# Will this change to a Trainium2 kernel pass its check?

The kernel runs 4 model parts in a row (aimv2, gmlpb, mamba370, rnnt) on the 8 cores of one Trainium2 chip. It is written with Tile and Bass and kept as a source tree under src/, which a build step joins into one file. The check builds it, runs it in the instruction-level simulator with the race detector on, and compares the outputs with a reference. The source before the change passes.

## The change

~~~diff
--- a/src/aimv2/attend.py
+++ b/src/aimv2/attend.py
@@ -1,7 +1,7 @@
 from src.aimv2.config import FREE, ROWS, TOKENS, WIDTHS
 from src.common import tokens
 from src.common.env import ACT, ALU, AXIS_X, BF16, F32
-from src.common.section import flips, product
+from src.common.pe import flips, product
 PARTS = ((0, 4), (4, 10))
 SPARE = slice(1280, 1408)
 SENT = {3: (0, 0), 5: (4, 0), 7: (6, 1), 9: (8, 1)}
--- a/src/aimv2/back.py
+++ b/src/aimv2/back.py
@@ -2,7 +2,9 @@
 from src.aimv2.weights import WIDE
 from src.common.env import ACT, ALU, BF16, F32
 from src.common.filler import Filler
-from src.common.section import Section, flips, product
+from src.common.norms import rstd_wide
+from src.common.pe import flips, product
+from src.common.section import Section
 from src.common.tokens import AB, OWN
 from src.common.warm import warm
 HEAD = ((0, AB), (AB, OWN))
@@ -14,7 +16,7 @@
         self.rstd = env.tile("a.rstd", [128, OWN], F32)
         self.sqs = [env.tile("a.sq", [128, OWN], BF16) for _ in range(3)]
     def part(self, sec, part, late, gate=None):
-        env, w, mix, xo, ones, eps = self.env, self.env["a.wo"], self.env[f"a.mixr{part}"], self.env["a.xoT"], self.env["c.ones"], self.env["c.eps"]
+        env, w, mix, xo, ones = self.env, self.env["a.wo"], self.env[f"a.mixr{part}"], self.env["a.xoT"], self.env["c.ones"]
         lo, hi = HEAD[part]
         own, x1, rstd, sqs, cell, g = slice(lo, hi), self.x1, self.rstd, self.sqs, sec.cell, env["a.vec"]["g_m"]
         crstd, cx1, csq = sec.part(rstd), sec.parts(x1, K), [cell(t) for t in sqs]
@@ -35,8 +37,7 @@
                 step()
         total(K - 2)
         total(K - 1)
-        sec.do("act", [css, cell(eps)], [crstd], "activation", out=rstd[:, own], in_=ss, func=ACT.Ln, scale=1.0 / DIM, bias=eps[:, 0:1])
-        sec.do("act", [], [crstd], "activation", out=rstd[:, own], in_=rstd[:, own], func=ACT.Exp, scale=-0.5)
+        rstd_wide(env, sec, rstd[:, own], ss, DIM, css, crstd)
         def normed(j):
             sec.do("dve", [cx1[j], crstd, cell(env["a.cols"])], [cell(self.h2[j])], "scalar_tensor_tensor", out=self.h2[j][:, own], in0=x1[:, j, own], scalar=g[:, j : j + 1], in1=rstd[:, own], op0=ALU.mult, op1=ALU.mult)
         return [lambda j=j: normed(j) for j in range(K)]
--- a/src/aimv2/embed.py
+++ b/src/aimv2/embed.py
@@ -2,7 +2,7 @@
 from src.common import tokens
 from src.common.env import BF16
 from src.common.exchange import Exchange
-from src.common.section import flips
+from src.common.pe import flips
 from src.common.vectors import Columns, rows_of
 def columns(env):
     g = env.keep("a.ga", [128, K], BF16)
--- a/src/aimv2/front.py
+++ b/src/aimv2/front.py
@@ -1,8 +1,10 @@
 from src.aimv2.attend import Attend
 from src.aimv2.config import DIM, FREE, K, ROWS, SCALE, TOKENS, WIDTHS
-from src.common.env import ACT, ALU, BF16, EPS, F32
+from src.common.env import ACT, ALU, BF16, F32
 from src.common.filler import Filler
-from src.common.section import Section, flips, product
+from src.common.norms import rstd_column
+from src.common.pe import flips, product
+from src.common.section import Section
 WARM = 40
 class Front(Attend):
     def __init__(self, env):
@@ -22,15 +24,13 @@
         self.css, self.crstd = [c(self.ss) for _ in range(ROWS)], [c(self.rstd) for _ in range(ROWS)]
         self.ch = [c(self.h) for _ in range(ROWS)]
         self.cws = sec.parts(self.w, K)
-        self.half = sec.cell(self.env["c.minus_half"])
     def warm(self):
         ones, ps = self.env["c.ones"], self.t[1][:, 0:128]
         self.sec.pe([self.sec.cell(ones)], [self.ct[1]], [("matmul", (ps,), dict(lhsT=ones[:], rhs=ones[:], start=True, stop=True)) for _ in range(WARM)])
     def square(self, i):
         ss, rstd = self.ss[:, i : i + 1], self.rstd[:, i : i + 1]
         self.sec.do("act", [self.cx[i]], [self.cjunk, self.css[i]], "activation", out=self.junk[:], in_=self.x[i][:], func=ACT.Square, scale=1.0 / 32, accum_out=ss)
-        self.sec.do("pool", [self.css[i]], [self.crstd[i]], "tensor_scalar", out=rstd, in0=ss, scalar1=EPS, scalar2=None, op0=ALU.add)
-        self.sec.do("pool", [self.half], [self.crstd[i]], "tensor_tensor", out=rstd, in0=rstd, in1=self.env["c.minus_half"][:], op=ALU.pow)
+        rstd_column(self.env, self.sec, rstd, ss, self.css[i], self.crstd[i])
     def scale(self, i):
         self.sec.do("dve", [self.cx[i], self.crstd[i]], [self.cxn[i % 3]], "tensor_scalar",
                     out=self.xn[i % 3][:], in0=self.x[i][:], scalar1=self.rstd[:, i : i + 1], scalar2=None, op0=ALU.mult)
--- a/src/common/consts.py
+++ b/src/common/consts.py
@@ -1,4 +1,4 @@
-from src.common.env import ALU, BF16, F32
+from src.common.env import ALU, BF16
 def identity(env, name="c.ident"):
     nc = env.nc
     t = env.keep(name, [128, 128], BF16)
@@ -15,10 +15,4 @@
     nc.gpsimd.memset(t[:], 1.0)
     nc.gpsimd.affine_select(out=t[:], in_=t[:], pattern=[[1, width]], compare_op=ALU.is_ge, fill=0.0, base=0, channel_multiplier=-1)
     return t
-def identity_f32(env, n, name="c.ident32"):
-    nc = env.nc
-    t = env.keep(name, [n, n], F32)
-    nc.gpsimd.memset(t[:], 0.0)
-    nc.gpsimd.affine_select(out=t[:], in_=t[:], pattern=[[-1, n]], compare_op=ALU.not_equal, fill=1.0, base=0, channel_multiplier=1)
-    return t
 
--- a/src/common/norms.py
+++ b/src/common/norms.py
@@ -1,24 +1,18 @@
 from src.common.env import ACT, ALU, EPS, F32
 def constants(env):
-    t = env.keep("c.minus_half", [128, 1], F32)
-    env.nc.gpsimd.memset(t[:], -0.5)
-    t = env.keep("c.eps", [128, 1], F32)
-    env.nc.gpsimd.memset(t[:], EPS)
-def rsqrt(env, out, sum_square, scale=1.0):
-    nc = env.nc
-    p, n = out.shape
-    nc.vector.tensor_scalar(out=out, in0=sum_square, scalar1=scale, scalar2=EPS, op0=ALU.mult, op1=ALU.add)
-    nc.gpsimd.tensor_tensor(out=out, in0=out, in1=env["c.minus_half"][0:p, 0:1].to_broadcast([p, n]), op=ALU.pow)
-def rsqrt_wide(env, out, sum_square, scale):
-    nc = env.nc
-    p = out.shape[0]
-    nc.scalar.activation(out=out, in_=sum_square, func=ACT.Ln, scale=scale, bias=env["c.eps"][0:p, 0:1])
-    nc.scalar.activation(out=out, in_=out, func=ACT.Exp, scale=-0.5)
-def layer_norm_steps(env, sec, out, cout, x, cx, stats, row):
-    cstats, crow, half, p = sec.cell(stats), sec.cell(row), env["c.minus_half"], out.shape[0]
-    cx = cx if isinstance(cx, list) else [cx]
-    sec.do("dve", [cstats], [crow], "bn_aggr", out=row[:, 0:2], in_=stats[:])
-    sec.do("pool", [], [crow], "tensor_scalar", out=row[:, 2:3], in0=row[:, 1:2], scalar1=EPS, scalar2=None, op0=ALU.add)
-    sec.do("pool", [sec.cell(half)], [crow], "tensor_tensor", out=row[:, 2:3], in0=row[:, 2:3], in1=half[0:p, 0:1], op=ALU.pow)
+    for name, value in (("c.minus_half", -0.5), ("c.eps", EPS)):
+        env.nc.gpsimd.memset(env.keep(name, [128, 1], F32)[:], value)
+def rstd_column(env, sec, out, mean_square, cin, cout):
+    half = env["c.minus_half"]
+    sec.do("pool", [cin], [cout], "tensor_scalar", out=out, in0=mean_square, scalar1=EPS, scalar2=None, op0=ALU.add)
+    sec.do("pool", [sec.cell(half)], [cout], "tensor_tensor", out=out, in0=out, in1=half[0 : out.shape[0], 0:1], op=ALU.pow)
+def rstd_wide(env, sec, out, total, size, cin, cout):
+    eps = env["c.eps"]
+    sec.do("act", [cin, sec.cell(eps)], [cout], "activation", out=out, in_=total, func=ACT.Ln, scale=1.0 / size, bias=eps[:, 0:1])
+    sec.do("act", [], [cout], "activation", out=out, in_=out, func=ACT.Exp, scale=-0.5)
+def layer_norm(env, sec, out, cout, x, cx, stats, row):
+    crow = sec.cell(row)
+    sec.do("dve", [sec.cell(stats)], [crow], "bn_aggr", out=row[:, 0:2], in_=stats[:])
+    rstd_column(env, sec, row[:, 2:3], row[:, 1:2], crow, crow)
     sec.do("dve", [*cx, crow], [cout], "tensor_scalar", out=out, in0=x, scalar1=row[:, 0:1], scalar2=row[:, 2:3], op0=ALU.subtract, op1=ALU.mult)
 
--- /dev/null
+++ b/src/common/pe.py
@@ -0,0 +1,14 @@
+def matmul(out, lhsT, rhs, start, stop, check=True):
+    more = {} if check else {"skip_group_check": True}
+    return ("matmul", (out,), dict(lhsT=lhsT, rhs=rhs, start=start, stop=stop, **more))
+def product(out, pairs):
+    n = len(pairs)
+    return [matmul(out, a, b, i == 0, i == n - 1) for i, (a, b) in enumerate(pairs)]
+def biased(outs, rows, ones):
+    return [matmul(o, r, ones, i == 0, False, check=False) for i, (o, r) in enumerate(zip(outs, rows))]
+def added(out, pairs, last=True):
+    n = len(pairs)
+    return [matmul(out, a, b, False, last and i == n - 1, check=False) for i, (a, b) in enumerate(pairs)]
+def flips(outs, ins, ident):
+    return [("transpose", (o, i, ident), {}) for o, i in zip(outs, ins)]
+
--- a/src/common/section.py
+++ b/src/common/section.py
@@ -90,14 +90,4 @@
             ins = getattr(engine, call)(*more, **args)
         ins.then_inc(self.sem["pe"], 1)
         self._note("pe", reads, writes)
-def product(out, pairs, **more):
-    n = len(pairs)
-    return [("matmul", (out,), dict(lhsT=a, rhs=b, start=i == 0, stop=i == n - 1, **more)) for i, (a, b) in enumerate(pairs)]
-def biased(outs, rows, ones):
-    return [("matmul", (o,), dict(lhsT=r, rhs=ones, start=i == 0, stop=False, skip_group_check=True)) for i, (o, r) in enumerate(zip(outs, rows))]
-def added(out, pairs):
-    n = len(pairs)
-    return [("matmul", (out,), dict(lhsT=a, rhs=b, start=False, stop=i == n - 1, skip_group_check=True)) for i, (a, b) in enumerate(pairs)]
-def flips(outs, ins, ident):
-    return [("transpose", (o, i, ident), {}) for o, i in zip(outs, ins)]
 
--- a/src/common/vectors.py
+++ b/src/common/vectors.py
@@ -1,5 +1,6 @@
 from src.common.env import BF16, F32
-from src.common.section import Section, flips
+from src.common.pe import flips
+from src.common.section import Section
 class Columns:
     def __init__(self, env, name, parts, width=128):
         self.env, self.name, self.width = env, name, width
--- a/src/gmlpb/inner.py
+++ b/src/gmlpb/inner.py
@@ -1,7 +1,8 @@
 from src.common.env import ACT, ALU, BF16, F32
 from src.common.exchange import Exchange
-from src.common.norms import layer_norm_steps
-from src.common.section import Section, added, biased, flips
+from src.common.norms import layer_norm
+from src.common.pe import added, biased, flips
+from src.common.section import Section
 from src.gmlpb.config import HALF, K, OWN, U
 FREE = 512
 def exchange(env):
@@ -13,7 +14,7 @@
     with Section(env, "gnorm") as sec:
         stats, row = env.tile("g.stat", [OWN, 1, 6], F32), env.tile("g.row", [OWN, 4], F32)
         sec.do("dve", [sec.cell(x)], [sec.cell(stats)], "bn_stats", out=stats[:, 0, :], in_=x[:, 0:512])
-        layer_norm_steps(env, sec, n[:], sec.cell(n), x[:, 0:512], sec.cell(x), stats, row)
+        layer_norm(env, sec, n[:], sec.cell(n), x[:, 0:512], [sec.cell(x)], stats, row)
 def flip(env):
     n, vec, bias, ident, ones = env["g.n"], env["g.vec"], env["g.bias"], env["c.ident"], env["c.ones"]
     h = env.keep("g.h", [128, K, OWN], BF16)
@@ -40,7 +41,7 @@
             sec.pe([sec.cell(h), sec.cell(w)], [bank], [("matmul", (ps[0:OWN, :],), dict(lhsT=h[:, k, :], rhs=w[:, k, FREE * c : FREE * (c + 1)], start=False, stop=k == K - 1)) for k in range(K)])
             sec.do("act", [bank], [craw[c]], "activation", out=raw[:, FREE * c : FREE * (c + 1)], in_=ps[0:OWN, :], func=ACT.Gelu_apprx_tanh)
             sec.do("dve", [craw[c]], [cstats], "bn_stats", out=stats[:, c, :], in_=raw[:, FREE * c : FREE * (c + 1)])
-        layer_norm_steps(env, sec, sent[:], sec.cell(sent), raw[:], craw, stats, row)
+        layer_norm(env, sec, sent[:], sec.cell(sent), raw[:], craw, stats, row)
 def main_half(env):
     h, w, bias, ones = env["g.h"], env["g.wmain"], env["g.bias"], env["c.ones"]
     u = env.keep("g.u", [OWN, U, OWN], BF16)
--- a/src/gmlpb/outer.py
+++ b/src/gmlpb/outer.py
@@ -1,6 +1,7 @@
 from src.common.env import ACT, ALU, BF16, F32
 from src.common.exchange import Exchange
-from src.common.section import Section, biased, flips, product
+from src.common.pe import biased, flips, product
+from src.common.section import Section
 from src.gmlpb.config import DIM, FT, HALF, K, OWN, SPLIT, TOKENS, U, WIDE
 def exchange(env, f):
     back = env.keep(f"g.back{f}", [OWN, 8, OWN], BF16)
--- a/src/gmlpb/weights.py
+++ b/src/gmlpb/weights.py
@@ -1,6 +1,6 @@
 from src.common import tokens
 from src.common.env import ALU, AXIS_X, BF16, F32
-from src.common.section import flips, product
+from src.common.pe import flips, product
 from src.common.stream import tiles
 from src.common.vectors import Columns, rows_of
 from src.gmlpb.config import DIM, FT, HALF, K, OWN, TOKENS, U, WIDE
--- a/src/mamba370/enter.py
+++ b/src/mamba370/enter.py
@@ -1,11 +1,8 @@
-from src.common.env import ACT, ALU, BF16, F32
+from src.common.env import ALU, BF16, F32
 from src.common.exchange import Exchange
+from src.common.norms import rstd_wide
 from src.common.section import Section
 from src.mamba370.config import HALF, KJ, OWN
-def rstd_wide(env, sec, out, ss, css, size):
-    eps = env["c.eps"]
-    sec.do("act", [css, sec.cell(eps)], [sec.cell(out)], "activation", out=out[:], in_=ss, func=ACT.Ln, scale=1.0 / size, bias=eps[:, 0:1])
-    sec.do("act", [], [sec.cell(out)], "activation", out=out[:], in_=out[:], func=ACT.Exp, scale=-0.5)
 def exchange(env):
     h = env.keep("m.h", [128, 8, KJ * OWN], BF16)
     return Exchange(env, "rows", h[:], repeat="R p c -> S p R c")
@@ -19,6 +16,6 @@
         x = y[:, :, 0:OWN]
         sec.do("dve", [sec.cell(y)], [sec.cell(sq)], "tensor_tensor", out=sq[:], in0=x, in1=x, op=ALU.mult)
         sec.pe([sec.cell(sq), sec.cell(ones)], [bank], [("matmul", (ps[:, 0:OWN],), dict(lhsT=ones[:], rhs=sq[:, k, :], start=k == 0, stop=k == KJ - 1)) for k in range(KJ)])
-        rstd_wide(env, sec, rstd, ps[:, 0:OWN], bank, HALF)
+        rstd_wide(env, sec, rstd[:], ps[:, 0:OWN], HALF, bank, sec.cell(rstd))
         sec.do("dve", [sec.cell(y), sec.cell(rstd)], [sec.cell(own)], "tensor_tensor", out=own[:], in0=x, in1=rstd[:].unsqueeze(1).to_broadcast([128, KJ, OWN]), op=ALU.mult)
 
--- a/src/mamba370/leave.py
+++ b/src/mamba370/leave.py
@@ -1,7 +1,8 @@
 from src.common.env import ALU, BF16, F32
-from src.common.section import Section, flips
+from src.common.norms import rstd_wide
+from src.common.pe import flips
+from src.common.section import Section
 from src.mamba370.config import DIM, INNER, KJ, KO, OWN
-from src.mamba370.enter import rstd_wide
 NJ = DIM // 128
 def tile(env, sec, j, ks=range(KO)):
     wo, got, ps = env["m.wo"], env["m.got"][:].rearrange("p r f t -> p (r f) t"), env.banks[1 + j // KJ]
@@ -23,7 +24,7 @@
         tile(env, sec, 0)
         gate.open(sec, "pe")
         sec.pe([sec.cell(sq), sec.cell(ones)], [bank], [("matmul", (ps[:, 0:OWN],), dict(lhsT=ones[:], rhs=sq[:, k, :], start=k == 0, stop=k == KO - 1)) for k in range(KO)])
-        rstd_wide(env, sec, rstd, ps[:, 0:OWN], bank, INNER)
+        rstd_wide(env, sec, rstd[:], ps[:, 0:OWN], INNER, bank, sec.cell(rstd))
         for j in range(1, KJ):
             tile(env, sec, j)
         add(env, sec, 0)
--- a/src/mamba370/mixer.py
+++ b/src/mamba370/mixer.py
@@ -1,7 +1,7 @@
 from src.common import tokens
 from src.common.env import ACT, ALU, BF16, F32
 from src.common.exchange import Exchange
-from src.common.section import flips
+from src.common.pe import flips
 from src.mamba370.config import HEAD, OWN, OWN_HEADS, PACK, T, TOKENS, VT
 AFTER = [TOKENS + sum(TOKENS - 128 * (s + 1) for s in range(r)) for r in range(T)]
 class Mixer:
--- a/src/mamba370/project.py
+++ b/src/mamba370/project.py
@@ -1,6 +1,6 @@
 from src.common import tokens
 from src.common.env import ACT, ALU, BF16, F32
-from src.common.section import product
+from src.common.pe import product
 from src.mamba370.config import KJ, OWN, OWN_HEADS, T, TAPS, TOKENS, UT, VAL, VT
 ORDER = (2, 3, 0, 1)
 def natural(out, src):
--- a/src/rnnt/head.py
+++ b/src/rnnt/head.py
@@ -1,6 +1,7 @@
 from src.common.env import ALU, BF16, F32
-from src.common.section import Section, flips
-from src.mamba370.enter import rstd_wide
+from src.common.pe import flips
+from src.common.section import Section
+from src.common.norms import rstd_wide
 from src.rnnt.config import DIM, K, ROWS, U
 from src.rnnt.weights import BIAS
 def bias_calls(ps, tiles, bias, at, ones):
@@ -31,7 +32,7 @@
         for n in range(2):
             sec.pe(rest, [ups[n][1]], bias_calls(ups[n][0], range(n * half, (n + 1) * half), bias, BIAS["b_mup"][0], ones))
         sec.pe(rest, [b[3][1]], bias_calls(b[3][0], tiles, bias, BIAS["b_mdown"][0], ones))
-        rstd_wide(env, sec, rstd, pv[:, 0:ROWS], cpv, DIM)
+        rstd_wide(env, sec, rstd[:], pv[:, 0:ROWS], DIM, cpv, cell(rstd))
         sec.do("dve", [cell(rstd)], [cell(c)], "tensor_tensor", out=c[:], in0=c[:], in1=spread(rstd[:]), op=ALU.mult)
         vec = env["r.vec"]
         for k in range(K):
--- a/src/rnnt/recur.py
+++ b/src/rnnt/recur.py
@@ -1,5 +1,6 @@
 from src.common.env import ACT, ALU, BF16, F32
-from src.common.section import Section, added, biased
+from src.common.pe import added, biased
+from src.common.section import Section
 from src.rnnt.config import G, K, ROWS, SEQS, STEPS
 from src.rnnt.weights import BIAS
 DRIVE = ((0, 5), (2, 6), (1, 7))
--- a/src/rnnt/weights.py
+++ b/src/rnnt/weights.py
@@ -1,5 +1,5 @@
 from src.common.env import BF16
-from src.common.section import flips
+from src.common.pe import flips
 from src.common.stream import tiles
 from src.common.vectors import Columns, rows_of
 from src.rnnt.config import DIM, GATES, K, SEQS, U, UP
~~~

## Review

The diff moves product, biased, added and flips from src/common/section.py to src/common/pe.py, drops layer_norm_steps, rsqrt, rsqrt_wide and identity_f32, and changes the signature of rstd_wide. Which lines of src/ still name any of these helpers, and does each have a matching hunk in the diff?

~~~text
$ grep -rnE '\b(product|biased|added|identity_f32|rsqrt|rsqrt_wide|layer_norm_steps|rstd_wide|minus_half)\b|import.*flips|c\.eps' src
src/aimv2/front.py:5:from src.common.section import Section, flips, product
src/aimv2/front.py:25:        self.half = sec.cell(self.env["c.minus_half"])
src/aimv2/front.py:33:        self.sec.do("pool", [self.half], [self.crstd[i]], "tensor_tensor", out=rstd, in0=rstd, in1=self.env["c.minus_half"][:], op=ALU.pow)
src/aimv2/front.py:51:        self.sec.pe([*self.cws, self.ch[i]], [cps], product(out, pairs))
src/aimv2/embed.py:5:from src.common.section import flips
src/aimv2/attend.py:4:from src.common.section import flips, product
src/aimv2/attend.py:37:        parts = [product(s[:, FREE * g : FREE * g + n], [(q, self.k[:, FREE * g : FREE * g + n])]) for g, n in enumerate(WIDTHS)]
src/aimv2/attend.py:58:        self.sec.pe([*self.cv, *self.cpT[i % 2]], [self.cs2[buf]], product(out, [(pT[:, r, :], self.v[:, r, :]) for r in range(ROWS)]))
src/aimv2/back.py:5:from src.common.section import Section, flips, product
src/aimv2/back.py:17:        env, w, mix, xo, ones, eps = self.env, self.env["a.wo"], self.env[f"a.mixr{part}"], self.env["a.xoT"], self.env["c.ones"], self.env["c.eps"]
src/aimv2/back.py:27:            sec.pe([cell(w), cell(mix)], [cps], product(ps[:, own], [(w[:, k, 128 * j : 128 * (j + 1)], mix[:, k, :]) for k in range(K)]))
src/aimv2/back.py:69:                calls = product(ps[:, 0:OWN], [(pair[n][:, k, at : at + 128], h2[k][:]) for k in range(K)])
src/aimv2/back.py:88:            calls = product(ps[:, 0:OWN], [(w[:, k, 128 * j : 128 * (j + 1)], hid[lo + k][:]) for w, lo, hi, _ in cws for k in range(hi - lo)])
src/schedule.py:19:    Buf("c.minus_half", 4, "a.embed", "end"),
src/schedule.py:20:    Buf("c.eps", 4, "a.embed", "end"),
src/common/section.py:93:def product(out, pairs, **more):
src/common/section.py:96:def biased(outs, rows, ones):
src/common/section.py:98:def added(out, pairs):
src/common/consts.py:18:def identity_f32(env, n, name="c.ident32"):
src/common/vectors.py:2:from src.common.section import Section, flips
src/common/norms.py:3:    t = env.keep("c.minus_half", [128, 1], F32)
src/common/norms.py:5:    t = env.keep("c.eps", [128, 1], F32)
src/common/norms.py:7:def rsqrt(env, out, sum_square, scale=1.0):
src/common/norms.py:11:    nc.gpsimd.tensor_tensor(out=out, in0=out, in1=env["c.minus_half"][0:p, 0:1].to_broadcast([p, n]), op=ALU.pow)
src/common/norms.py:12:def rsqrt_wide(env, out, sum_square, scale):
src/common/norms.py:15:    nc.scalar.activation(out=out, in_=sum_square, func=ACT.Ln, scale=scale, bias=env["c.eps"][0:p, 0:1])
src/common/norms.py:17:def layer_norm_steps(env, sec, out, cout, x, cx, stats, row):
src/common/norms.py:18:    cstats, crow, half, p = sec.cell(stats), sec.cell(row), env["c.minus_half"], out.shape[0]
src/gmlpb/inner.py:3:from src.common.norms import layer_norm_steps
src/gmlpb/inner.py:4:from src.common.section import Section, added, biased, flips
src/gmlpb/inner.py:16:        layer_norm_steps(env, sec, n[:], sec.cell(n), x[:, 0:512], sec.cell(x), stats, row)
src/gmlpb/inner.py:43:        layer_norm_steps(env, sec, sent[:], sec.cell(sent), raw[:], craw, stats, row)
src/gmlpb/inner.py:52:            sec.pe([sec.cell(bias), sec.cell(ones)], [sec.bank(ps)], biased([outs[f] for f in fs], [bias[:, cols[f]] for f in fs], ones[0:1, 0:OWN]))
src/gmlpb/inner.py:54:            sec.pe([sec.cell(h), sec.cell(w)], [sec.bank(ps)], [c for f in fs for c in added(outs[f], [(w[:, k, cols[f]], h[:, k, :]) for k in range(K)])])
src/gmlpb/weights.py:3:from src.common.section import flips, product
src/gmlpb/weights.py:68:            calls += product(ps[0:OWN, 128 * a : 128 * (a + 1)], [(parts[:, h, at : at + 1].to_broadcast([128, OWN]), ident[:]) for h in range(2)])
src/gmlpb/outer.py:3:from src.common.section import Section, biased, flips, product
src/gmlpb/outer.py:16:            sec.pe([cell(got), cell(env["g.wpos"])], [bank], product(ps[0:OWN, 0:width], [(got[:, s, OWN * f : OWN * (f + 1)], w[:, s, width * n : width * (n + 1)]) for s in range(8)]))
src/gmlpb/outer.py:30:            sec.pe([cell(bias), cell(ones)], [bank], biased([ps[:, 0:OWN]], [bias[:, cols]], ones[0:1, 0:OWN]))
src/mamba370/core.py:14:        u = lambda f, k: p.product(*b[k], env["m.wue"], slice(128 * f, 128 * (f + 1)))
(61 lines in all)
~~~

The result showed 40 of 61 lines; rows for src/rnnt and most of src/mamba370 are cut off, and the pattern finds flips only on import lines, so the list of users is incomplete. The diff's layer_norm now passes crow to rstd_column as both read and write. How does src/common/section.py turn reads and writes into waits, and does one cell in both lists wait on itself?

~~~text
$ cat -n src/common/section.py | sed -n '1,80p'
1	LANES = 2
2	ENGINES = {"pe": "tensor", "act": "scalar", "dve": "vector", "pool": "gpsimd", "sp": "sync"}
3	class Cell:
4	    def __init__(self, tile, bank=False):
5	        self.tile, self.bank = tile, bank
6	        self.wrote = None
7	        self.readers = {}
8	class Section:
9	    def __init__(self, env, name):
10	        self.env, self.name = env, name
11	        env.sections += 1
12	        self.lane = env.sections % LANES
13	        self.eng, self.sem, self.count = {}, {}, {}
14	        self.seen = {}
15	        self.cells, self.whole = [], {}
16	        self.done = {}
17	    def engine(self, e):
18	        if e not in self.eng:
19	            self.eng[e] = getattr(self.env.nc, ENGINES[e])
20	            key = (e, self.lane)
21	            if key not in self.env.lanes:
22	                self.env.lanes[key] = self.env.tc.alloc_semaphore(f"steps_{e}{self.lane}")
23	            self.sem[e], self.count[e] = self.env.lanes[key], 0
24	        return self.eng[e]
25	    def __enter__(self):
26	        self.guard = self.env.tc.tile_critical(name=self.name, done=self.done)
27	        self.guard.__enter__()
28	        return self
29	    def __exit__(self, *error):
30	        if error[0] is None:
31	            last = {}
32	            for c in self.cells:
33	                for e, n in (*c.readers.items(), *([c.wrote] if c.wrote else [])):
34	                    key = (id(c.tile), e)
35	                    last[key] = (max(n, last.get(key, (0, None))[0]), c.tile)
36	            for e in self.eng:
37	                self.done.setdefault((self.sem[e], self.count[e]), [])
38	            for (_, e), (n, tile) in last.items():
39	                self.done.setdefault((self.sem[e], n), []).append(tile)
40	        return self.guard.__exit__(*error)
41	    def part(self, tile):
42	        self.cells.append(Cell(tile))
43	        return self.cells[-1]
44	    def parts(self, tile, n):
45	        return [self.part(tile) for _ in range(n)]
46	    def cell(self, tile):
47	        return self._one(tile, False)
48	    def bank(self, tile):
49	        return self._one(tile, True)
50	    def bank_part(self, tile):
51	        self.cells.append(Cell(tile, bank=True))
52	        return self.cells[-1]
53	    def _one(self, tile, bank):
54	        if id(tile) not in self.whole:
55	            self.cells.append(Cell(tile, bank))
56	            self.whole[id(tile)] = self.cells[-1]
57	        return self.whole[id(tile)]
58	    def _wait(self, e, other, count):
59	        if self.seen.get((e, other), 0) < count:
60	            self.eng[e].wait_ge(self.sem[other], count)
61	            self.seen[e, other] = count
62	    def _waits(self, e, reads, writes):
63	        need = {}
64	        for c in (*reads, *writes):
65	            if c.wrote and (c.wrote[0] != e or e != "pe"):
66	                need[c.wrote[0]] = max(need.get(c.wrote[0], 0), c.wrote[1])
67	        for c in (*writes, *(c for c in reads if c.bank)):
68	            for other, n in c.readers.items():
69	                if other != e:
70	                    need[other] = max(need.get(other, 0), n)
71	        for other, n in need.items():
72	            self._wait(e, other, n)
73	    def _note(self, e, reads, writes):
74	        self.count[e] += 1
75	        for c in reads:
76	            c.readers[e] = self.count[e]
77	        for c in writes:
78	            c.wrote, c.readers = (e, self.count[e]), {}
79	    def do(self, e, reads, writes, call, *more, **args):
80	        engine = self.engine(e)
~~~

Lines 62-78 of src/common/section.py take both lists together, note readers first and then the write that clears them, so crow in both lists gives no self-wait beyond its last write. The diff replaces two act steps in part of src/aimv2/back.py with rstd_wide. How are ss, css and crstd built there, and do the same reads and writes reach those steps?

~~~text
$ cat -n src/aimv2/back.py | sed -n '1,62p'
1	from src.aimv2.config import DIM, HID, K
2	from src.aimv2.weights import WIDE
3	from src.common.env import ACT, ALU, BF16, F32
4	from src.common.filler import Filler
5	from src.common.section import Section, flips, product
6	from src.common.tokens import AB, OWN
7	from src.common.warm import warm
8	HEAD = ((0, AB), (AB, OWN))
9	class Project:
10	    def __init__(self, env):
11	        self.env = env
12	        self.x1 = env.keep("a.x1", [128, K, OWN], F32)
13	        self.h2 = env.kept["a.h2"] = [env.tile("a.h2", [128, OWN], BF16) for _ in range(K)]
14	        self.rstd = env.tile("a.rstd", [128, OWN], F32)
15	        self.sqs = [env.tile("a.sq", [128, OWN], BF16) for _ in range(3)]
16	    def part(self, sec, part, late, gate=None):
17	        env, w, mix, xo, ones, eps = self.env, self.env["a.wo"], self.env[f"a.mixr{part}"], self.env["a.xoT"], self.env["c.ones"], self.env["c.eps"]
18	        lo, hi = HEAD[part]
19	        own, x1, rstd, sqs, cell, g = slice(lo, hi), self.x1, self.rstd, self.sqs, sec.cell, env["a.vec"]["g_m"]
20	        crstd, cx1, csq = sec.part(rstd), sec.parts(x1, K), [cell(t) for t in sqs]
21	        banks = [(env.banks[b], sec.bank(env.banks[b])) for b in range(4, 8)]
22	        ss, css = banks[3][0][:, own], banks[3][1]
23	        def total(j):
24	            sec.pe([cell(ones), csq[j % 3]], [css], [("matmul", (ss,), dict(lhsT=ones[:], rhs=sqs[j % 3][:, own], start=j == 0, stop=j == K - 1))])
25	        for j in range(K):
26	            ps, cps = banks[j % 3]
27	            sec.pe([cell(w), cell(mix)], [cps], product(ps[:, own], [(w[:, k, 128 * j : 128 * (j + 1)], mix[:, k, :]) for k in range(K)]))
28	            if j == 0 and gate:
29	                gate.open(sec, "pe")
30	            if j > 1:
31	                total(j - 2)
32	            sec.do("dve", [cps, cell(xo)], [cx1[j]], "tensor_tensor", out=x1[:, j, own], in0=ps[:, own], in1=xo[:, j, own], op=ALU.add)
33	            sec.do("act", [cx1[j]], [csq[j % 3]], "activation", out=sqs[j % 3][:, own], in_=x1[:, j, own], func=ACT.Square)
34	            for step in late.take(1):
35	                step()
36	        total(K - 2)
37	        total(K - 1)
38	        sec.do("act", [css, cell(eps)], [crstd], "activation", out=rstd[:, own], in_=ss, func=ACT.Ln, scale=1.0 / DIM, bias=eps[:, 0:1])
39	        sec.do("act", [], [crstd], "activation", out=rstd[:, own], in_=rstd[:, own], func=ACT.Exp, scale=-0.5)
40	        def normed(j):
41	            sec.do("dve", [cx1[j], crstd, cell(env["a.cols"])], [cell(self.h2[j])], "scalar_tensor_tensor", out=self.h2[j][:, own], in0=x1[:, j, own], scalar=g[:, j : j + 1], in1=rstd[:, own], op0=ALU.mult, op1=ALU.mult)
42	        return [lambda j=j: normed(j) for j in range(K)]
43	def project(env, gate, before):
44	    p = Project(env)
45	    with Section(env, "wo") as sec:
46	        for step in before:
47	            step(sec)
48	        late = p.part(sec, 0, Filler())
49	        warm(env, sec, 4, 0)
50	        last = p.part(sec, 1, Filler(late), gate)
51	        sec.engine("act").preload_act_table(ACT.Silu)
52	        for step in last:
53	            step()
54	def hidden(env, chunks, first, last, filler):
55	    h2 = env["a.h2"]
56	    hid = env.kept.setdefault("a.hid", []) or env["a.hid"]
57	    if first == 0:
58	        hid += [env.tile("a.hid", [128, OWN], BF16) for _ in range(HID)]
59	    acts = [env.tile("a.silu", [128, OWN], F32) for _ in range(3)]
60	    wide = WIDE
61	    with Section(env, f"ffn{first}") as sec:
62	        ch2, cact = [sec.cell(t) for t in h2], [sec.cell(t) for t in acts]
~~~

The grep before left 21 lines unseen, so the users of the moved helpers in the rest of src/mamba370 and in src/rnnt are not known. Which lines there call rstd_wide, which calls carry extra keyword arguments, and does any other top-level layer_norm or matmul function exist in src/?

~~~text
$ grep -rnE '(mamba370|rnnt).*nothing|def (layer_norm|matmul|rstd_column|rstd_wide|pe)\b|skip_group_check|minus_half|\b(rstd_wide|rsqrt|rsqrt_wide|identity_f32)\(' src
src/aimv2/front.py:25:        self.half = sec.cell(self.env["c.minus_half"])
src/aimv2/front.py:33:        self.sec.do("pool", [self.half], [self.crstd[i]], "tensor_tensor", out=rstd, in0=rstd, in1=self.env["c.minus_half"][:], op=ALU.pow)
src/schedule.py:19:    Buf("c.minus_half", 4, "a.embed", "end"),
src/common/section.py:86:    def pe(self, reads, writes, calls):
src/common/section.py:97:    return [("matmul", (o,), dict(lhsT=r, rhs=ones, start=i == 0, stop=False, skip_group_check=True)) for i, (o, r) in enumerate(zip(outs, rows))]
src/common/section.py:100:    return [("matmul", (out,), dict(lhsT=a, rhs=b, start=False, stop=i == n - 1, skip_group_check=True)) for i, (a, b) in enumerate(pairs)]
src/common/consts.py:18:def identity_f32(env, n, name="c.ident32"):
src/common/norms.py:3:    t = env.keep("c.minus_half", [128, 1], F32)
src/common/norms.py:7:def rsqrt(env, out, sum_square, scale=1.0):
src/common/norms.py:11:    nc.gpsimd.tensor_tensor(out=out, in0=out, in1=env["c.minus_half"][0:p, 0:1].to_broadcast([p, n]), op=ALU.pow)
src/common/norms.py:12:def rsqrt_wide(env, out, sum_square, scale):
src/common/norms.py:18:    cstats, crow, half, p = sec.cell(stats), sec.cell(row), env["c.minus_half"], out.shape[0]
src/gmlpb/outer.py:35:                sec.pe([cell(prod), cell(w)], [bank], [("matmul", (ps[:, 0:OWN],), dict(lhsT=w[:, FT * r + f, 128 * j : 128 * (j + 1)], rhs=prod[:, r, :], start=False, stop=f == FT - 1 and r == 7, skip_group_check=True)) for r in range(8)])
src/mamba370/leave.py:26:        rstd_wide(env, sec, rstd, ps[:, 0:OWN], bank, INNER)
src/mamba370/enter.py:5:def rstd_wide(env, sec, out, ss, css, size):
src/mamba370/enter.py:22:        rstd_wide(env, sec, rstd, ps[:, 0:OWN], bank, HALF)
src/mamba370/mixer.py:49:        sec.pe([self.project.cuc[f], sec.cell(d)], [sec.bank(ps)], [("matmul", (ps[:],), dict(lhsT=d[:, f, :], rhs=self.uc[:, f, :], start=True, stop=False, skip_group_check=True))])
src/mamba370/mixer.py:57:            calls.append(("matmul", (out[:, 128 * r : 128 * (r + 1)],), dict(lhsT=vdt[:, r, h, :], rhs=fade[:, 128 * r : 128 * (r + 1)], start=False, stop=last, skip_group_check=True)))
src/mamba370/mixer.py:59:                calls.append(("matmul", (out[:, 128 * (r + 1) :],), dict(lhsT=vdt[:, r, h, :], rhs=fade[:, AFTER[r] : AFTER[r] + TOKENS - 128 * (r + 1)], start=False, stop=False, skip_group_check=True)))
src/rnnt/recur.py:36:        sec.pe([sec.cell(ident), self.cdrive[part]], [sec.bank(ps)], [("matmul", (out,), dict(lhsT=ident[:], rhs=self.drive[:, K * part : K * (part + 1), cols], start=True, stop=False, skip_group_check=True))])
src/rnnt/recur.py:43:            calls += [("matmul", (out[:, g, :],), dict(lhsT=w[:, k, at : at + 128], rhs=prev[:, k, :], start=part == 2 and k == 0, stop=k == K - 1, skip_group_check=True)) for k in range(K)]
src/rnnt/head.py:7:    return [("matmul", (ps[:, ROWS * m : ROWS * (m + 1)],), dict(lhsT=bias[:, at + 128 * t : at + 128 * (t + 1)], rhs=ones[0:1, 0:ROWS], start=m == 0, stop=False, skip_group_check=True)) for m, t in enumerate(tiles)]
src/rnnt/head.py:9:    return [("matmul", (ps[:, ROWS * m : ROWS * (m + 1)],), dict(lhsT=w[:, k, 128 * t : 128 * (t + 1)], rhs=rhs[:, k, :], start=False, stop=k == last, skip_group_check=True)) for m, t in enumerate(tiles) for k in ks]
src/rnnt/head.py:34:        rstd_wide(env, sec, rstd, pv[:, 0:ROWS], cpv, DIM)
~~~

No keyword reaches product, biased or added on the lines shown; lines 38-39 of src/aimv2/back.py use css, cell(eps) and crstd, the cells that the new rstd_wide uses there. The new src/common/pe.py adds a module and its top-level names to the joined kernel. How does src/build.py find modules and keep equal names apart?

~~~text
$ grep -rnE . src/build.py
1:"""Joins the modules under src/ into the graded kernel file: python src/build.py [output file].
3:The modules import each other as usual, by full path: "from src.common.arena import place", "from src.common import arena".
4:The walk starts at src/main.py. In the joined file each module's top-level names get the module's path as a prefix, so two
5:modules may use the same name. Not supported: "import *", imports of src modules inside a function, look-ups of a
6:module's names by string (globals(), getattr on a module), assignments to another module's names.
7:"""
8:import ast
9:import json
10:import sys
11:from pathlib import Path
13:SRC = Path(__file__).resolve().parent
14:NAME = (SRC / "NAME").read_text().strip()
15:FUNCS = (ast.FunctionDef, ast.AsyncFunctionDef, ast.Lambda)
16:COMPS = (ast.ListComp, ast.SetComp, ast.DictComp, ast.GeneratorExp)
19:def path_of(module):
20:    return SRC.parent / (module.replace(".", "/") + ".py")
23:def bound(nodes):
24:    """Names that these statements bind in their own scope."""
25:    out, todo = set(), list(nodes)
26:    while todo:
27:        n = todo.pop()
28:        if isinstance(n, (ast.FunctionDef, ast.AsyncFunctionDef, ast.ClassDef)):
29:            out.add(n.name)
30:        elif isinstance(n, (ast.Import, ast.ImportFrom)):
31:            out |= {(a.asname or a.name).split(".")[0] for a in n.names}
32:        elif isinstance(n, COMPS):
33:            todo += [x for x in ast.walk(n) if isinstance(x, ast.NamedExpr)]
34:        elif not isinstance(n, ast.Lambda):
35:            if isinstance(n, ast.Name) and not isinstance(n.ctx, ast.Load):
36:                out.add(n.id)
37:            if isinstance(n, (ast.ExceptHandler, ast.MatchAs, ast.MatchStar)) and n.name:
38:                out.add(n.name)
39:            todo += ast.iter_child_nodes(n)
40:    return out
43:class Module:
44:    def __init__(self, name):
45:        self.name, self.text = name, path_of(name).read_text()
46:        self.tree = ast.parse(self.text, str(path_of(name)))
47:        self.prefix = "" if name == "src.main" else name.removeprefix("src.").replace(".", "_") + "__"
48:        self.names, self.modules, self.drop, self.edits, self.strong, self.futures = {}, {}, [], [], set(), []
(182 lines in all)
~~~

The diff looks up env["c.minus_half"] and env["c.eps"] at each step and env.keep inside an expression in constants. What do keep, tile and the lookup in src/common/env.py return, and does a repeated lookup give the same object, which cell in src/common/section.py keys by id?

~~~text
$ grep -rnE . src/common/env.py
1:from concourse import mybir
2:BF16 = mybir.dt.bfloat16
3:F32 = mybir.dt.float32
4:ACT = mybir.ActivationFunctionType
5:ALU = mybir.AluOpType
6:AXIS_X = mybir.AxisListType.X
7:CORES = 8
8:EPS = 1e-5
9:class Env:
10:    def __init__(self, tc, ins, outs, arena):
11:        self.tc, self.nc, self.ins, self.outs, self.arena = tc, tc.nc, ins, outs, arena
12:        self.bf16 = BF16
13:        self.banks, self.turns = [], {}
14:        self.sections, self.lanes = 0, {}
15:        self.pid = self.nc.sync.partition_id()
16:        self.kept = {}
17:    def tile(self, name, shape, dtype):
18:        return self.arena.tile(name, shape, dtype)
19:    def bank(self, name, shape, dtype):
20:        if not self.banks:
21:            return self.arena.bank(name, shape, dtype)
22:        plan = self.arena.banks[name]
23:        turn = self.turns[name] = self.turns.get(name, -1) + 1
24:        ap = self.banks[plan.bank + turn % plan.bufs][0 : shape[0]]
25:        ap = ap if dtype == F32 else ap.bitcast(dtype)
26:        if len(shape) == 2:
27:            return ap[:, 0 : shape[1]]
28:        n = 1
29:        for x in shape[1:]:
30:            n *= x
31:        names = "abcd"[: len(shape) - 1]
32:        return ap[:, 0:n].rearrange(f"p ({' '.join(names)}) -> p {' '.join(names)}", **dict(zip(names[:-1], shape[1:-1])))
33:    def whole_banks(self):
34:        self.banks = [self.arena.bank(f"b{b}", [128, 512], F32) for b in range(8)]
35:    def keep(self, name, shape, dtype):
36:        self.kept[name] = self.arena.tile(name, shape, dtype)
37:        return self.kept[name]
38:    def __getitem__(self, name):
39:        return self.kept[name]
~~~

src/build.py line 47 gives each module other than src.main a prefix for its names, and in src/common/env.py keep (lines 35-37) stores the object that it returns and the lookup (lines 38-39) returns the stored one. Which lines import from src/common/section.py or enter.py?

~~~text
$ grep -rnE 'rnnt.*|from src\.(common\.(section|norms|consts)|mamba370\.enter) import .*|import (section|norms|consts)|[^.](product|biased|added)\(.*(skip|stop|last)|^ .*= (biased|added|product)\(' src
src/main.py:6:        "rnnt_h0": (ALL, None),
src/main.py:18:def tile_stack_aimv2_gmlpb_mamba370_rnnt_kernel(tc, ins, outs):
src/NAME:1:stack_aimv2_gmlpb_mamba370_rnnt
src/aimv2/front.py:5:from src.common.section import Section, flips, product
src/aimv2/embed.py:5:from src.common.section import flips
src/aimv2/attend.py:4:from src.common.section import flips, product
src/aimv2/back.py:5:from src.common.section import Section, flips, product
src/aimv2/back.py:69:                calls = product(ps[:, 0:OWN], [(pair[n][:, k, at : at + 128], h2[k][:]) for k in range(K)])
src/aimv2/back.py:88:            calls = product(ps[:, 0:OWN], [(w[:, k, 128 * j : 128 * (j + 1)], hid[lo + k][:]) for w, lo, hi, _ in cws for k in range(hi - lo)])
src/schedule.py:3:from src.common import consts, norms
src/schedule.py:7:from src.common.section import Section
src/schedule.py:13:from src.rnnt import head as rnnt_head, plan as rnnt_plan, recur, weights as rnnt_weights
src/schedule.py:22:BUFS = SHARED + aimv2_plan.BUFS + gmlpb_plan.BUFS + mamba_plan.BUFS + rnnt_plan.BUFS
src/schedule.py:107:    states = rnnt_weights.vectors(env)
src/schedule.py:117:        rnnt_weights.load(env, name)
src/schedule.py:124:        rnnt_weights.load(env, name)
src/schedule.py:130:    rnnt_head.head(env)
src/common/vectors.py:2:from src.common.section import Section, flips
src/gmlpb/inner.py:3:from src.common.norms import layer_norm_steps
src/gmlpb/inner.py:4:from src.common.section import Section, added, biased, flips
src/gmlpb/weights.py:3:from src.common.section import flips, product
src/gmlpb/weights.py:68:            calls += product(ps[0:OWN, 128 * a : 128 * (a + 1)], [(parts[:, h, at : at + 1].to_broadcast([128, OWN]), ident[:]) for h in range(2)])
src/gmlpb/outer.py:3:from src.common.section import Section, biased, flips, product
src/mamba370/core.py:2:from src.common.section import Section
src/mamba370/project.py:3:from src.common.section import product
src/mamba370/project.py:49:            calls += product(out[:, r, :], [(upper[:, 0:128] if k == r else ones[:], adt[:, k, :]) for k in range(r + 1)])
src/mamba370/leave.py:2:from src.common.section import Section, flips
src/mamba370/leave.py:4:from src.mamba370.enter import rstd_wide
src/mamba370/enter.py:3:from src.common.section import Section
src/mamba370/mixer.py:4:from src.common.section import flips
src/rnnt/recur.py:2:from src.common.section import Section, added, biased
src/rnnt/recur.py:3:from src.rnnt.config import G, K, ROWS, SEQS, STEPS
src/rnnt/recur.py:4:from src.rnnt.weights import BIAS
src/rnnt/head.py:2:from src.common.section import Section, flips
src/rnnt/head.py:3:from src.mamba370.enter import rstd_wide
src/rnnt/head.py:4:from src.rnnt.config import DIM, K, ROWS, U
src/rnnt/head.py:5:from src.rnnt.weights import BIAS
src/rnnt/plan.py:2:from src.rnnt.config import DIM, G, GATES, K, ROWS, SEQS, U, UP
src/rnnt/weights.py:2:from src.common.section import flips
src/rnnt/weights.py:5:from src.rnnt.config import DIM, GATES, K, SEQS, U, UP
(44 lines in all)
~~~

src/common/env.py line 36 hands each name to arena.tile, so placement follows from there. What does src/common/arena.py do with the name?

~~~text
$ grep -rnE . src/common/arena.py
1:from dataclasses import dataclass
2:SBUF_BYTES = 207 * 1024
3:BANK_BYTES = 2048
4:@dataclass(frozen=True)
5:class Buf:
6:    name: str
7:    bytes: int
8:    first: str
9:    last: str
10:    bufs: int = 1
11:    @property
12:    def size(self):
13:        return -(-self.bytes // 32) * 32 * self.bufs
14:@dataclass(frozen=True)
15:class Bank:
16:    name: str
17:    bank: int
18:    banks: int = 1
19:    bufs: int = 1
20:def fit(bufs, order):
21:    done = []
22:    for b in bufs:
23:        span = (order[b.first], order[b.last])
24:        assert span[0] <= span[1], b
25:        taken = sorted((o, o + d.size) for d, s, o in done if s[0] <= span[1] and span[0] <= s[1])
26:        at = 0
27:        for lo, hi in taken:
28:            if at + b.size <= lo:
29:                break
30:            at = max(at, hi)
31:        if at + b.size > SBUF_BYTES:
32:            return None, b
33:        done.append((b, span, at))
34:    return {b.name: (at, b) for b, _, at in done}, None
35:def place(bufs, order, tries=400):
36:    bufs = sorted(bufs, key=lambda b: (-b.size * (1 + order[b.last] - order[b.first]), b.name))
37:    for _ in range(tries):
38:        found, stuck = fit(bufs, order)
39:        if found:
40:            return found
(61 lines in all)
~~~

src/common/arena.py keys placement by Buf name; the importers of the moved helpers shown have hunks in the diff, with four of 44 lines cut. Which lines still use EPS, self.half, norms or consts, and is craw a list as the new code requires?

~~~text
$ grep -rnE '\bEPS\b|\.half\b|\bnorms\.|\bconsts\.|\bcraw\b|n\], F32|width\], |128\], (F32|BF16)\)$|"g\.(row|stat|sent|raw|srow|sstat)|identity_f32|ident32|rstd = ' src
src/aimv2/front.py:3:from src.common.env import ACT, ALU, BF16, EPS, F32
src/aimv2/front.py:15:        self.rstd = env.tile("a.rstd1", [128, ROWS], F32)
src/aimv2/front.py:22:        self.css, self.crstd = [c(self.ss) for _ in range(ROWS)], [c(self.rstd) for _ in range(ROWS)]
src/aimv2/front.py:25:        self.half = sec.cell(self.env["c.minus_half"])
src/aimv2/front.py:30:        ss, rstd = self.ss[:, i : i + 1], self.rstd[:, i : i + 1]
src/aimv2/front.py:32:        self.sec.do("pool", [self.css[i]], [self.crstd[i]], "tensor_scalar", out=rstd, in0=ss, scalar1=EPS, scalar2=None, op0=ALU.add)
src/aimv2/front.py:33:        self.sec.do("pool", [self.half], [self.crstd[i]], "tensor_tensor", out=rstd, in0=rstd, in1=self.env["c.minus_half"][:], op=ALU.pow)
src/aimv2/weights.py:14:    w = env.keep("a.wqkv", [128, 3, K, 128], BF16)
src/aimv2/attend.py:13:        self.v = env.keep("a.v", [128, ROWS, 128], BF16)
src/aimv2/back.py:14:        self.rstd = env.tile("a.rstd", [128, OWN], F32)
src/schedule.py:32:    consts.identity(env)
src/schedule.py:33:    consts.ones(env)
src/schedule.py:34:    norms.constants(env)
src/schedule.py:35:    consts.upper(env, 512)
src/schedule.py:90:    side.send(env["g.sent"][:].rearrange("p (s f) -> p s f", s=8))
src/common/consts.py:4:    t = env.keep(name, [128, 128], BF16)
src/common/consts.py:9:    t = env.keep(name, [128, 128], BF16)
src/common/consts.py:14:    t = env.keep(name, [128, width], BF16)
src/common/consts.py:18:def identity_f32(env, n, name="c.ident32"):
src/common/consts.py:20:    t = env.keep(name, [n, n], F32)
src/common/vectors.py:8:        self.raw = env.tile(name + ".raw", [self.rows, width], BF16)
src/common/env.py:8:EPS = 1e-5
src/common/norms.py:1:from src.common.env import ACT, ALU, EPS, F32
src/common/norms.py:6:    env.nc.gpsimd.memset(t[:], EPS)
src/common/norms.py:10:    nc.vector.tensor_scalar(out=out, in0=sum_square, scalar1=scale, scalar2=EPS, op0=ALU.mult, op1=ALU.add)
src/common/norms.py:21:    sec.do("pool", [], [crow], "tensor_scalar", out=row[:, 2:3], in0=row[:, 1:2], scalar1=EPS, scalar2=None, op0=ALU.add)
src/gmlpb/inner.py:14:        stats, row = env.tile("g.stat", [OWN, 1, 6], F32), env.tile("g.row", [OWN, 4], F32)
src/gmlpb/inner.py:33:    sent = env.keep("g.sent", [OWN, HALF], BF16)
src/gmlpb/inner.py:36:        stats, row = env.tile("g.stat", [OWN, chunks, 6], F32), env.tile("g.row", [OWN, 4], F32)
src/gmlpb/inner.py:37:        craw, cstats = sec.parts(raw, chunks), sec.cell(stats)
src/gmlpb/inner.py:41:            sec.do("act", [bank], [craw[c]], "activation", out=raw[:, FREE * c : FREE * (c + 1)], in_=ps[0:OWN, :], func=ACT.Gelu_apprx_tanh)
src/gmlpb/inner.py:42:            sec.do("dve", [craw[c]], [cstats], "bn_stats", out=stats[:, c, :], in_=raw[:, FREE * c : FREE * (c + 1)])
src/gmlpb/inner.py:43:        layer_norm_steps(env, sec, sent[:], sec.cell(sent), raw[:], craw, stats, row)
src/gmlpb/plan.py:22:    Buf("g.stat", 3 * 6 * 4, "a.down", "g.in", bufs=2),
src/gmlpb/plan.py:23:    Buf("g.row", 16, "a.down", "g.in", bufs=2),
src/gmlpb/plan.py:27:    Buf("g.sent", HALF * 2, "g.in", "g.in"),
src/gmlpb/outer.py:16:            sec.pe([cell(got), cell(env["g.wpos"])], [bank], product(ps[0:OWN, 0:width], [(got[:, s, OWN * f : OWN * (f + 1)], w[:, s, width * n : width * (n + 1)]) for s in range(8)]))
src/mamba370/plan.py:23:    Buf("m.half", 256, "a.f0", "g.pos"),
src/mamba370/enter.py:15:    rstd = env.tile("m.rs", [128, OWN], F32)
src/mamba370/weights.py:24:    half = env.keep("m.half", [2, 128], BF16)
(43 lines in all)
~~~

Line 5 of src/mamba370/enter.py defines the old rstd_wide, and the diff drops ACT from that file and changes the argument order at its callers. Is ACT used elsewhere in the file, which cell did the old helper write, and does the new call name the same tile?

~~~text
$ cat -n src/mamba370/enter.py | sed -n '1,25p'
1	from src.common.env import ACT, ALU, BF16, F32
2	from src.common.exchange import Exchange
3	from src.common.section import Section
4	from src.mamba370.config import HALF, KJ, OWN
5	def rstd_wide(env, sec, out, ss, css, size):
6	    eps = env["c.eps"]
7	    sec.do("act", [css, sec.cell(eps)], [sec.cell(out)], "activation", out=out[:], in_=ss, func=ACT.Ln, scale=1.0 / size, bias=eps[:, 0:1])
8	    sec.do("act", [], [sec.cell(out)], "activation", out=out[:], in_=out[:], func=ACT.Exp, scale=-0.5)
9	def exchange(env):
10	    h = env.keep("m.h", [128, 8, KJ * OWN], BF16)
11	    return Exchange(env, "rows", h[:], repeat="R p c -> S p R c")
12	def norm(env):
13	    y, ones = env["g.yT"], env["c.ones"]
14	    sq = env.tile("m.sq0", [128, KJ, OWN], BF16)
15	    rstd = env.tile("m.rs", [128, OWN], F32)
16	    own = env.keep("m.own", [128, KJ, OWN], BF16)
17	    with Section(env, "menter") as sec:
18	        ps, bank = env.banks[0], sec.bank(env.banks[0])
19	        x = y[:, :, 0:OWN]
20	        sec.do("dve", [sec.cell(y)], [sec.cell(sq)], "tensor_tensor", out=sq[:], in0=x, in1=x, op=ALU.mult)
21	        sec.pe([sec.cell(sq), sec.cell(ones)], [bank], [("matmul", (ps[:, 0:OWN],), dict(lhsT=ones[:], rhs=sq[:, k, :], start=k == 0, stop=k == KJ - 1)) for k in range(KJ)])
22	        rstd_wide(env, sec, rstd, ps[:, 0:OWN], bank, HALF)
23	        sec.do("dve", [sec.cell(y), sec.cell(rstd)], [sec.cell(own)], "tensor_tensor", out=own[:], in0=x, in1=rstd[:].unsqueeze(1).to_broadcast([128, KJ, OWN]), op=ALU.mult)
~~~

The new call in src/rnnt/head.py passes pv[:, 0:ROWS], DIM, cpv and cell(rstd). How are rstd, pv, cpv and cell bound there, and does the local name cell or spread change what the step writes?

~~~text
$ cat -n src/rnnt/head.py | sed -n '1,50p'
1	from src.common.env import ALU, BF16, F32
2	from src.common.section import Section, flips
3	from src.mamba370.enter import rstd_wide
4	from src.rnnt.config import DIM, K, ROWS, U
5	from src.rnnt.weights import BIAS
6	def bias_calls(ps, tiles, bias, at, ones):
7	    return [("matmul", (ps[:, ROWS * m : ROWS * (m + 1)],), dict(lhsT=bias[:, at + 128 * t : at + 128 * (t + 1)], rhs=ones[0:1, 0:ROWS], start=m == 0, stop=False, skip_group_check=True)) for m, t in enumerate(tiles)]
8	def sum_calls(ps, tiles, w, rhs, ks, last):
9	    return [("matmul", (ps[:, ROWS * m : ROWS * (m + 1)],), dict(lhsT=w[:, k, 128 * t : 128 * (t + 1)], rhs=rhs[:, k, :], start=False, stop=k == last, skip_group_check=True)) for m, t in enumerate(tiles) for k in ks]
10	def head(env):
11	    bias, ones, y2, ident = env["r.bias"], env["c.ones"], env["m.yT"], env["c.ident"]
12	    x, c, xb, sq = env.tile("r.x", [128, K, ROWS], F32), env.tile("r.c", [128, K, ROWS], F32), env.tile("r.xb", [128, K, ROWS], BF16), env.tile("r.xb", [128, K, ROWS], BF16)
13	    rstd, h, hid = env.tile("r.rstd", [128, ROWS], F32), env.tile("r.h", [128, K, ROWS], BF16), env.tile("r.hid", [128, U, ROWS], BF16)
14	    y, out = env.tile("r.yT", [128, K, ROWS], BF16), env.keep("r.y", [ROWS, DIM], BF16)
15	    tiles, half = range(K), U // 2
16	    with Section(env, "rhead") as sec:
17	        cell = sec.cell
18	        b = [(p, sec.bank(p)) for p in env.banks]
19	        flat = lambda ps, n=K: ps[:, 0 : n * ROWS].rearrange("p (k t) -> p k t", k=n)
20	        spread = lambda ap: ap.unsqueeze(1).to_broadcast([128, K, ROWS])
21	        rest = [cell(bias), cell(ones)]
22	        (ps, cps), (pm, cpm), (pv, cpv), ups = b[6], b[7], b[0], (b[1], b[5])
23	        sec.pe(rest, [cps], bias_calls(ps, tiles, bias, BIAS["b_o"][0], ones))
24	        sec.pe([cell(env["r.trail"]), cell(env["r.wo"])], [cps], sum_calls(ps, tiles, env["r.wo"], env["r.trail"], range(K), K - 1))
25	        sec.do("dve", [cps, cell(y2)], [cell(x)], "tensor_tensor", out=x[:], in0=flat(ps), in1=y2[:, 0:K, 0:ROWS], op=ALU.add)
26	        sec.do("dve", [cell(x)], [cell(xb)], "tensor_copy", out=xb[:], in_=x[:])
27	        sec.pe([cell(xb), cell(ones)], [cpm], [("matmul", (pm[:, 0:ROWS],), dict(lhsT=ones[:], rhs=xb[:, k, :], start=k == 0, stop=k == K - 1)) for k in range(K)])
28	        sec.do("dve", [cpm, cell(x)], [cell(c)], "scalar_tensor_tensor", out=c[:], in0=spread(pm[:, 0:ROWS]), scalar=-1.0 / DIM, in1=x[:], op0=ALU.mult, op1=ALU.add)
29	        sec.do("dve", [cell(c)], [cell(sq)], "tensor_tensor", out=sq[:], in0=c[:], in1=c[:], op=ALU.mult)
30	        sec.pe([cell(sq), cell(ones)], [cpv], [("matmul", (pv[:, 0:ROWS],), dict(lhsT=ones[:], rhs=sq[:, k, :], start=k == 0, stop=k == K - 1)) for k in range(K)])
31	        for n in range(2):
32	            sec.pe(rest, [ups[n][1]], bias_calls(ups[n][0], range(n * half, (n + 1) * half), bias, BIAS["b_mup"][0], ones))
33	        sec.pe(rest, [b[3][1]], bias_calls(b[3][0], tiles, bias, BIAS["b_mdown"][0], ones))
34	        rstd_wide(env, sec, rstd, pv[:, 0:ROWS], cpv, DIM)
35	        sec.do("dve", [cell(rstd)], [cell(c)], "tensor_tensor", out=c[:], in0=c[:], in1=spread(rstd[:]), op=ALU.mult)
36	        vec = env["r.vec"]
37	        for k in range(K):
38	            sec.do("dve", [cell(c), cell(env["r.cols"])], [sec.part(h)], "tensor_scalar", out=h[:, k, :], in0=c[:, k, :], scalar1=vec["g_m"][:, k : k + 1], scalar2=vec["b_m"][:, k : k + 1], op0=ALU.mult, op1=ALU.add)
39	        hs = sec.cells[-K:]
40	        chid = sec.parts(hid, 2)
41	        for n in range(2):
42	            pu, cpu = ups[n]
43	            sec.pe([*hs, cell(env["r.wup"])], [cpu], sum_calls(pu, range(n * half, (n + 1) * half), env["r.wup"], h, range(K), K - 1))
44	            sec.do("dve", [cpu], [chid[n]], "tensor_scalar", out=hid[:, n * half : (n + 1) * half, :], in0=flat(pu, half), scalar1=0.0, scalar2=None, op0=ALU.max)
45	        for n in range(2):
46	            sec.pe([chid[n], cell(env["r.wdown"])], [b[3][1]], sum_calls(b[3][0], tiles, env["r.wdown"], hid, range(n * half, (n + 1) * half), U - 1))
47	        sec.do("dve", [b[3][1], cell(x)], [cell(y)], "tensor_tensor", out=y[:], in0=flat(b[3][0]), in1=x[:], op=ALU.add)
48	        pt, cpt = b[4]
49	        tr = pt[0:ROWS].bitcast(BF16)[:, 0:DIM].rearrange("p (k d) -> p k d", k=K)
50	        sec.pe([cell(y), cell(ident)], [cpt], flips([tr[:, k, :] for k in tiles], [y[:, k, :] for k in tiles], ident[:]))
~~~

Lines 62-78 of src/common/section.py are read, while the bodies of do and pe were cut off at line 80. How do do and pe consume the call tuples that src/common/pe.py now builds, and is the form that matmul and flips return the one they unpack?

~~~text
$ cat -n src/common/section.py | sed -n '79,103p'
79	    def do(self, e, reads, writes, call, *more, **args):
80	        engine = self.engine(e)
81	        self._waits(e, reads, writes)
82	        ins = getattr(engine, call)(*more, **args)
83	        ins.then_inc(self.sem[e], 1)
84	        self._note(e, reads, writes)
85	        return ins
86	    def pe(self, reads, writes, calls):
87	        engine = self.engine("pe")
88	        self._waits("pe", reads, writes)
89	        for call, more, args in calls:
90	            ins = getattr(engine, call)(*more, **args)
91	        ins.then_inc(self.sem["pe"], 1)
92	        self._note("pe", reads, writes)
93	def product(out, pairs, **more):
94	    n = len(pairs)
95	    return [("matmul", (out,), dict(lhsT=a, rhs=b, start=i == 0, stop=i == n - 1, **more)) for i, (a, b) in enumerate(pairs)]
96	def biased(outs, rows, ones):
97	    return [("matmul", (o,), dict(lhsT=r, rhs=ones, start=i == 0, stop=False, skip_group_check=True)) for i, (o, r) in enumerate(zip(outs, rows))]
98	def added(out, pairs):
99	    n = len(pairs)
100	    return [("matmul", (out,), dict(lhsT=a, rhs=b, start=False, stop=i == n - 1, skip_group_check=True)) for i, (a, b) in enumerate(pairs)]
101	def flips(outs, ins, ident):
102	    return [("transpose", (o, i, ident), {}) for o, i in zip(outs, ins)]
~~~

Lines 86-92 of src/common/section.py unpack (call, more, args), the form that the diff's matmul and flips return; lines 17-34 of src/rnnt/head.py bind cell to sec.cell, pv to bank 0 and cpv to its cell, and spread is not used by the step. Open at the end: the rows cut from four of the greps and the inner parts of src/build.py. Does the changed kernel pass?

## Verdict

1. The change moves product, biased, added and flips to src/common/pe.py and merges the reciprocal-root steps into src/common/norms.py.
2. Lost wait in layer_norm: row's cell is now read and written by the first pool step. section.py:62-78 merges both lists, notes the read, then clears readers at the write. The wait on bn_aggr is the same and no self-wait is added. Closed.
3. Lost wait in back.py: lines 22 and 38-39 use css, cell(eps) and crstd; rstd_wide receives css and crstd, forms sec.cell(eps) itself, and takes DIM as size for the scale 1.0 / size. Closed.
4. Wrong cell or argument order: enter.py:7-8 wrote sec.cell(out), which is sec.cell(rstd); both new calls there and at head.py:34 pass size, source cell and result cell in the new order. Closed for these; leave.py:26 shows the same old call, with its bindings unread.
5. Constants: keep returns the stored object (env.py:35-39), so cells keyed by id agree; memset order is unchanged. front.py:25 is deleted and 33 is replaced by the rstd_column call. Closed.
6. PE groups: start, stop and skip_group_check equal section.py:93-100, since last defaults to True. Closed.
7. Names: build.py:47 prefixes them by module, src.main excepted; printed importers have hunks, and ACT leaves enter.py with its last use. Some grep rows were cut, so a missed import weighs most, but is unlikely. The instructions likely come out identical.

Forecast: passes.

## The check

~~~text
tile_stack_aimv2_gmlpb_mamba370_rnnt.py: 41 modules, 1870 lines
Relative error of output 0 in the simulator: 3.250e-03
Relative error of output 1 in the simulator: 5.164e-03
Relative error of output 2 in the simulator: 6.909e-03
Relative error of output 3 in the simulator: 8.130e-03
1 passed
~~~

## What the pass rests on

The run passed: 41 modules were joined and the four relative errors lie between 3.250e-03 and 8.130e-03. The diff now gives the source cell of every shown rstd_wide call through the parameter cin, and lines 58-72 of src/common/section.py turn it into the act wait on pe. Does the check fail when cin leaves the reads, and with which message?

In rstd_wide of src/common/norms.py, cin carries the PSUM bank's cell, so the Ln step on act waits for the pe count of the last matmul that adds the squares. In src/aimv2/back.py the earlier waits of act do not reach total(K - 2) and total(K - 1), lines 36-37 of the listing before the change: Square waits on dve and on older readers of its sq tile. Without cin nothing orders Ln's read of ss against these writes, so the race detector should report act reading bank 7 while pe writes it.

~~~diff
--- a/src/common/norms.py
+++ b/src/common/norms.py
@@ -8,7 +8,7 @@
     sec.do("pool", [sec.cell(half)], [cout], "tensor_tensor", out=out, in0=out, in1=half[0 : out.shape[0], 0:1], op=ALU.pow)
 def rstd_wide(env, sec, out, total, size, cin, cout):
     eps = env["c.eps"]
-    sec.do("act", [cin, sec.cell(eps)], [cout], "activation", out=out, in_=total, func=ACT.Ln, scale=1.0 / size, bias=eps[:, 0:1])
+    sec.do("act", [sec.cell(eps)], [cout], "activation", out=out, in_=total, func=ACT.Ln, scale=1.0 / size, bias=eps[:, 0:1])
     sec.do("act", [], [cout], "activation", out=out, in_=out, func=ACT.Exp, scale=-0.5)
 def layer_norm(env, sec, out, cout, x, cx, stats, row):
     crow = sec.cell(row)
~~~

Data race: the build should succeed, and the simulator should stop with RaceCondition between an activation at the Ln line of src/common/norms.py and a matmul from total in src/aimv2/back.py on the PSUM bank of ss.

~~~text
tile_stack_aimv2_gmlpb_mamba370_rnnt.py: 41 modules, 1870 lines
E   concourse.bass_interp.WorkerRaceCondition: Worker process crashed during simulation: 1 (exit code 1), 2 (exit code 1), 3 (exit code 1), 4 (exit code 1), 5 (exit code 1), 6 (exit code 1), 7 (exit code 1), 8 (exit code 1)
E   Worker 1 raised bass_rust.PsumBankConflict: PSUM bank conflict (core 0): Activation READ(b7_1355) and the earlier PE WRITE(b7_1355) both use PSUM bank 7, partitions 0-31, and nothing orders them: the earlier instruction is PE instruction #689 and engine Activation is only synchronized with PE instructions through #686. Two engines may not access one 2048-byte PSUM bank within the same 32-partition quadrant at the same time, reads included and whether or not their bytes overlap (here partitions 0-127 on PE and 0-127 on Activation): the bank is one single-ported RAM per partition and the hardware does not arbitrate. On trn2 the NEFF runs to completion and NRT reports TRAINIUM_NC_ERROR_TYPE_PSUM_COLLISION (NRT_EXEC_COMPLETED_WITH_ERR, code 1004), a colliding read can return corrupted data and a colliding Activation or DVE write is mostly dropped; measured for every pairing of a PE write, an Activation read or write and a DVE read or write in one block, clean across quadrants and across banks. Order the two with a semaphore wait, or put them on different banks. (neuron-cc's scheduler
E   Prior Instruction I-1501 :  PE Matmult wait:S[steps_act1]>=42 out=[dt.float32@b7_1355_set:[[512, 128], [1, 96]]] in=[dt.bfloat16@a_sq_1367_set:[[160, 128], [1, 96]], dt.bfloat16@c_ones_110_set:[[128, 128], [1, 128]]] start_tensor_calc=False stop_tensor_calc=True tile_size=(128, 128) tile_position=(0, 0)  update:S[steps_pe1]++1 layer=timed_kernel
E   Current Instruction I-1502 : ACT Activation wait:S[Pool_88]>=5 out=[dt.float32@a_rstd_1365_set:[[160, 128], [1, 96]]] in=[dt.float32@b7_1355_set:[[512, 128], [1, 96]], dt.float32@c_eps_114_set:[[1, 128], [1, 1]], 0.0009765625, 0] func=ActivationFunctionType.Ln  update:S[steps_act1]++1 layer=timed_kernel
E   Prior WRITE AP: PhysicalAccessPattern(ap=[[512, 128], [1, 96]], offset=0, dtype=dt.float32, dynamic_ap_info=None, memref='b7_1355', memsetref='b7_1355_set', shape_register=None, bass_ap=None)
E   Current READ AP: PhysicalAccessPattern(ap=[[512, 128], [1, 96]], offset=0, dtype=dt.float32, dynamic_ap_info=None, memref='b7_1355', memsetref='b7_1355_set', shape_register=None, bass_ap=None)
E   Prior Instruction Traceback:
E     File "test_sim_stack_aimv2_gmlpb_mamba370_rnnt.py", line 1161, in test_tile_stack_aimv2_gmlpb_mamba370_rnnt
E       _rtest()
E     File "test_sim_stack_aimv2_gmlpb_mamba370_rnnt.py", line 867, in test_tile_stack_aimv2_gmlpb_mamba370_rnnt
E       _ret = tile_stack_aimv2_gmlpb_mamba370_rnnt_kernel(tc, ins, outs)
E     File "src/main.py:19, in tile_stack_aimv2_gmlpb_mamba370_rnnt_kernel
E       schedule__run(tc, ins, outs)
E     File "src/schedule.py:29, in schedule__run
E       schedule__layers(env)
E     File "src/schedule.py:62, in schedule__layers
E       aimv2_back__project(env, arrived, [env["a.vec"].step])
E     File "src/aimv2/back.py:49, in aimv2_back__project
E       late = p.part(sec, 0, common_filler__Filler())
E     File "src/aimv2/back.py:39, in part
E       total(aimv2_config__K - 1)
E     File "src/aimv2/back.py:26, in total
E       sec.pe([cell(ones), csq[j % 3]], [css], [("matmul", (ss,), dict(lhsT=ones[:], rhs=sqs[j % 3][:, own], start=j == 0, stop=j == aimv2_config__K - 1))])
E     File "src/common/section.py:90, in pe
E       ins = getattr(engine, call)(*more, **args)
E   Current Instruction Traceback:
E     File "test_sim_stack_aimv2_gmlpb_mamba370_rnnt.py", line 1161, in test_tile_stack_aimv2_gmlpb_mamba370_rnnt
E       _rtest()
E     File "test_sim_stack_aimv2_gmlpb_mamba370_rnnt.py", line 867, in test_tile_stack_aimv2_gmlpb_mamba370_rnnt
E       _ret = tile_stack_aimv2_gmlpb_mamba370_rnnt_kernel(tc, ins, outs)
E     File "src/main.py:19, in tile_stack_aimv2_gmlpb_mamba370_rnnt_kernel
E       schedule__run(tc, ins, outs)
E     File "src/schedule.py:29, in schedule__run
E       schedule__layers(env)
E     File "src/schedule.py:62, in schedule__layers
E       aimv2_back__project(env, arrived, [env["a.vec"].step])
E     File "src/aimv2/back.py:49, in aimv2_back__project
E       late = p.part(sec, 0, common_filler__Filler())
E     File "src/aimv2/back.py:40, in part
E       common_norms__rstd_wide(env, sec, rstd[:, own], ss, aimv2_config__DIM, css, crstd)
...
E       sec.do("act", [sec.cell(eps)], [cout], "activation", out=out, in_=total, func=common_env__ACT.Ln, scale=1.0 / size, bias=eps[:, 0:1])
E     File "src/common/section.py:82, in do
E       ins = getattr(engine, call)(*more, **args)
E   (The other workers' errors are in this exception's `raised`, and on stderr.)
1 failed
~~~

## Why

The change keeps the wait that line 38 of src/aimv2/back.py had: css, the cell of PSUM bank 7, goes in as cin and stays among the reads of Ln on act. Lines 58-78 of src/common/section.py turn that read into a wait on pe's step semaphore for the last noted write, total(K - 1). The changed kernel passed. With cin out of the reads, worker 1 raised PsumBankConflict at that Ln: act was synchronized with PE through #686, while the matmul was #689. That run bears out this read in back.py; it isolates neither the other moved helpers nor the other callers of rstd_wide, which lost cin too.

In these runs the kernel held when Ln's reads listed the cell of the bank that pe had filled, and failed when that cell was left out.

Read before the verdict: src/common/section.py:1-80, src/aimv2/back.py:1-62, src/mamba370/enter.py:1-25, src/rnnt/head.py:1-50, src/common/section.py:79-103.
